# Will this change to a Trainium2 kernel pass its check?

The kernel runs 3 model parts in a row (commandr, nemotron, minicpmd) on the 8 cores of one Trainium2 chip. It is written with Tile and Bass and kept as a source tree under src/, which a build step joins into one file. The check builds it, runs it in the instruction-level simulator with the race detector on, and compares the outputs with a reference. The source before the change passes.

## The change

~~~diff
--- a/src/commandr/attention.py
+++ b/src/commandr/attention.py
@@ -13,7 +13,7 @@
         self.s, self.e = {}, {}
     def scores(self, i, heads, n):
         q, keys = self.qkv.qT, (i + 1) * P
-        s = self.k.bank(n, "scores")
+        s = self.k.bank("scores", at=n)
         for x, h in enumerate(heads):
             accumulate(self.k, s[:, x * keys : (x + 1) * keys], [(q[:, h, token_tile(i)], self.qkv.kT[:, :keys])])
         self.s[i, heads[0]] = s[:, : len(heads) * keys].rearrange("p (h k) -> p h k", h=len(heads))
@@ -44,7 +44,7 @@
         k, v = self.k, self.qkv.v
         if not hasattr(self, "mix"):
             self.mix = k.tile("mix", [P, HEADS, T])
-        o = k.bank(n, "weigh")
+        o = k.bank("weigh", at=n)
         for i in range(TT):
             accumulate(k, o[:, token_tile(i)], [(v[:, j, :], self.pT[:, h, block_of(i, j), :]) for j in range(i + 1)])
         copy = k.act.copy if h % 2 == 0 else k.dve.tensor_copy
--- a/src/commandr/mlp.py
+++ b/src/commandr/mlp.py
@@ -5,13 +5,11 @@
 class Mlp:
     def __init__(self, k, norm):
         self.k, self.norm, self.acc = k, norm, {}
-    def gate_bank(self, m):
-        return 2 + m % 2
     def project(self, kind, m, c0=0, c1=KC, alloc=True):
         group = group_of(m)
         col, per = (m - GROUPS[group][0]) * P, KC // PARTS[group]
         if alloc and c0 == 0:
-            self.acc[kind, m] = self.k.bank(self.gate_bank(m) if kind == "g" else 7, kind)
+            self.acc[kind, m] = self.k.bank(kind, i=m)
         return accumulate(
             self.k, self.acc[kind, m][:, :T],
             [(self.k.w[kind, group, c // per][:, c % per, col : col + P], self.norm.hT[c // 8][:, c % 8, :])
@@ -30,8 +28,8 @@
         self.k.dve.tensor_tensor(hid_out, self.s_s[:], u[:], op=ALU.mult)
     def hidden(self, m, hid_out, scale=False):
         k, group, norm = self.k, group_of(m), self.norm
-        gate = self.acc["g", m] = k.bank(self.gate_bank(m), "g")
-        up = self.acc["u", m] = k.bank(6 + (m + 1) % 2, "u")
+        gate = self.acc["g", m] = k.bank("g", i=m)
+        up = self.acc["u", m] = k.bank("u", i=m)
         g_s, s_s, u_s = (self.scratch(name) for name in ("g_s", "s_s", "u_s"))
         w = {kind: [k.w[kind, group, part][:] for part in range(PARTS[group])] for kind in "gu"}
         hT = [t[:] for t in norm.hT]
--- a/src/commandr/norm.py
+++ b/src/commandr/norm.py
@@ -24,14 +24,14 @@
         self.g_rows = k.tile("g_rows", [KG, D // KG])
         k.stream.rows(k.act, self.g_rows[:], k.ins["g_a"][:].rearrange("(b f) -> b f", b=KG))
     def spread_gain(self, n):
-        self.g_turned = self.k.bank(n, "gain", (P, 8, KG), BF16)
+        self.g_turned = self.k.bank("gain", (P, 8, KG), BF16, at=n)
         columns_of_rows(self.k, self.g_turned, self.g_rows, 8)
     def keep_gain(self):
         turned = self.g_turned[:].rearrange("p c b -> p b c")
         self.k.act.copy(self.g_f[:], turned)
         self.k.dve.tensor_copy(self.g[:], turned.unsqueeze(3).to_broadcast([P, KG, 8, RUN]))
     def warm_up(self, n, count, on=None):
-        keep_warm(self.k, count, self.k.bank(n, "warm")[:], on=None if on is None else on[:, :512])
+        keep_warm(self.k, count, self.k.bank("warm", at=n)[:], on=None if on is None else on[:, :512])
     def total(self, i, dve, act):
         k, xt = self.k, self.k.x[i]
         xc = self.xc[i] = k.tile(f"xc{i % 2}", [P, D])
@@ -54,7 +54,7 @@
     def centred(self, i):
         return self.xc[i][:].rearrange("t (b p c) -> t b c p", b=KG, c=8)
     def turn(self, i, b, n):
-        tp = self.tp[i, b] = self.k.bank(n, "xT", (P, 8, P), BF16)
+        tp = self.tp[i, b] = self.k.bank("xT", (P, 8, P), BF16, at=n)
         turn(self.k, [(tp[:, j, :], self.centred(i)[:, b, j, :]) for j in range(8)])
     def turn_dve(self, i, b):
         xT, xv = self.k.tile("xT", [P, 8, P]), self.centred(i)
@@ -81,7 +81,7 @@
     def split(self):
         self.spread.split(self.rstd[:])
     def broadcast(self, n):
-        bc = self.k.bank(n, "rstd_bc")
+        bc = self.k.bank("rstd_bc", at=n)
         self.spread.spread(bc[:, :T])
         self.k.dve.tensor_copy(self.rstd_bc[:], bc[:, :T])
     def take_power(self):
--- a/src/commandr/output.py
+++ b/src/commandr/output.py
@@ -12,8 +12,8 @@
         self.k, self.wino = k, wino
         self.all, self.sent = {}, {}
     def open(self):
-        self.wino.open_banks(OWN, ((0, 1), (4, 5)))
-        self.acc = self.k.bank(3, "mix2")
+        self.wino.open_banks(OWN)
+        self.acc = self.k.bank("mix2")
     def pairs(self, h, i, cols=slice(0, NO), cores=range(N_CORES)):
         return [(self.all[h][:, r, token_tile(i)], self.k.wo[h][:, r, cols]) for r in cores]
     def readers(self, h, instructions):
@@ -39,7 +39,6 @@
     def keep(self):
         self.x_mix = self.k.tile("x_mix", [P, NO], F32)
         self.k.dve.tensor_tensor(self.x_mix[:], self.acc[:], self.k.xres["xres2"][:, 0, :], op=ALU.add)
-LAST_BANKS = {2: (2, 3), 3: (6, 7), 4: (0, 1), 5: (2, 4)}
 class Down:
     def __init__(self, k, wino, mix):
         self.k, self.wino, self.mix = k, wino, mix
@@ -57,7 +56,7 @@
         return [self.wino.banks[g, i][:] for i in range(2)]
     def first_tiles_theirs(self, ready, behind):
         k, wino = self.k, self.wino
-        wino.open_banks(PARTNER, ((2, 3), (6, 7)))
+        wino.open_banks(PARTNER)
         self.common = k.tile("common_sums", [P, 3, HALF_N], F32)
         self.rest = k.tile("rest", [P, 2, 2, HALF_N], F32)
         sent = [k.tile(f"sent{g}", [P, 2, 2, HALF_N]) for g in PARTNER]
@@ -115,7 +114,7 @@
         return [(self.hid_all[m][:, r, token_tile(2)], self.k.wd[m][:, r, cols]) for m in range(FC) for r in range(DIE)]
     def last_tile_theirs(self, n):
         k, (_, first, width) = self.k, PIECES[n]
-        acc = k.bank(LAST_BANKS[n][0], f"theirs{n}")
+        acc = k.bank("theirs", i=n)
         sent, out = k.tile(f"sent{n}", [P, 1, width]), acc[:, :width]
         pairs = self.last_tile(slice(first, first + width))
         sum_and_store(k, f"their_piece{n}", [(pairs, out, lambda: k.dve.tensor_copy(sent[:, 0], out))], [acc],
@@ -124,7 +123,7 @@
     def finish(self, n, got):
         k, (_, first, width) = self.k, PIECES[n]
         rest = self.mix.x_mix[:, first : first + width]
-        acc = k.bank(LAST_BANKS[n][1], f"piece{n}")
+        acc = k.bank("piece", i=n)
         own, out = k.tile(f"fin_own{n}", [P, 1, width]), acc[:, :width]
         pairs = self.last_tile(slice(NO + first, NO + first + width))
         sum_and_store(
--- a/src/commandr/pair.py
+++ b/src/commandr/pair.py
@@ -2,7 +2,6 @@
 from src.common.base import ACT, ALU, F32, P
 from src.commandr.config import T
 HALF_T = T // 2
-PAIR_BANKS = {"g": (0, 1, 3, 4), "u": (5, 6, 2, 7)}
 PAIR_PLACES = {1: (0, 0), 6: (0, 1), 2: (1, 0), 3: (1, 1), 5: (2, 0), 4: (2, 1), 7: (3, 0)}
 class Pair:
     def __init__(self, k, norm):
@@ -29,7 +28,7 @@
         seven.form(self.k, "T", [self.weights(kind)])
     def half(self, kind, out=None):
         k, rstd = self.k, self.norm.rstd_bc
-        banks = [k.bank(b, f"pair_{kind}") for b in PAIR_BANKS[kind]]
+        banks = k.space.all_banks(f"pair_{kind}")
         product = lambda n: banks[PAIR_PLACES[n][0]][:, HALF_T * PAIR_PLACES[n][1] : HALF_T * (PAIR_PLACES[n][1] + 1)]
         scratch = k.tile("pair_scratch", [P, 4, HALF_T], F32)
         value = k.tile(f"pair_{kind}", [P, 2, 2, HALF_T], F32)
--- a/src/commandr/plan.py
+++ b/src/commandr/plan.py
@@ -1,4 +1,4 @@
-from src.common.arena import SMALL_END, family, in_kb
+from src.common.arena import SMALL_END, Plan, family, in_kb
 from src.common.base import KB
 _SMALL = 198.5
 _PLACES = {
@@ -28,4 +28,11 @@
            | family("fin", 0, 0, 38, 40.25, 42.5, 44.5) | family("fin_own", 28, 29, 182.5, 182.78125, 183.0625, 183.3125))
 PLACES = in_kb(_PLACES | _PIECES)
 SMALL = (int(_SMALL * KB) + 768, SMALL_END)
+BANKS = {
+    "q": (0, 2, 4), "kv": (1, 3, 5),
+    "g": (2, 3), "u": (7, 6), "pair_g": (0, 1, 3, 4), "pair_u": (5, 6, 2, 7),
+    "products0": (2, 3), "products1": (6, 7), "products2": (0, 1), "products3": (4, 5), "mix2": (3,),
+    "theirs": (0, 2, 2, 6), "piece": (1, 4, 3, 7),
+}
+PLAN = Plan(PLACES, SMALL, BANKS)
 
--- a/src/commandr/products.py
+++ b/src/commandr/products.py
@@ -1,7 +1,6 @@
 from src.common import seven
 from src.common.base import N_CORES, P
 from src.commandr.config import FC, NO, token_tile
-GROUPS_N = 4
 GROUP_N = NO // 2
 HALF_N = GROUP_N // 2
 PARTNER, OWN = (0, 1), (2, 3)
@@ -11,10 +10,9 @@
 class Products:
     def __init__(self, k):
         self.k, self.s, self.t, self.banks = k, {}, {}, {}
-    def open_banks(self, groups, numbers):
-        for g, pair in zip(groups, numbers):
-            for i in range(2):
-                self.banks[g, i] = self.k.bank(pair[i], f"products{g}")
+    def open_banks(self, groups):
+        for g in groups:
+            self.banks[g, 0], self.banks[g, 1] = self.k.space.all_banks(f"products{g}")
     def product(self, g, n):
         i, k = {2: (0, 0), 3: (0, 1), 1: (0, 2), 6: (0, 3), 4: (1, 0), 5: (1, 2), 7: (1, 3)}[n]
         return self.banks[g, i][:, HALF_N * k : HALF_N * (k + 1)]
--- a/src/commandr/qkv.py
+++ b/src/commandr/qkv.py
@@ -17,14 +17,14 @@
         return self.norm.hT[g][:, c, token_tile(i)]
     def project_kv(self, i, g, k=True, v=True):
         if (i, "kv") not in self.acc:
-            self.acc[i, "kv"] = self.k.bank(2 * i + 1, "kv")
+            self.acc[i, "kv"] = self.k.bank("kv", i=i)
         part = slice(0 if k else 1, 2 if v else 1)
         accumulate(self.k, self.acc[i, "kv"][:, part.start * P : part.stop * P],
                    [(self.activations(i, g, c), self.k.wkv[g][:, part, c, :]) for c in range(8)],
                    first=k and g == 0, last=v and g == KG - 1)
     def project_q(self, i, g, c0=0, c1=8):
         if (i, "q") not in self.acc:
-            self.acc[i, "q"] = self.k.bank(2 * i, "q")
+            self.acc[i, "q"] = self.k.bank("q", i=i)
         accumulate(self.k, self.acc[i, "q"][:],
                    [(self.activations(i, g, c), self.k.wq[g][c // 4][:, c % 4, :]) for c in range(c0, c1)],
                    first=g + c0 == 0, last=g == KG - 1 and c1 == 8)
@@ -55,7 +55,7 @@
             k.dve.tensor_tensor(rot[:, h0 : h0 + n, :], a[:, :n].rearrange("p h i e -> p h (i e)"),
                                 b[:, :n].rearrange("p h i e -> p h (i e)"), op=ALU.add)
     def transpose(self, i, n):
-        tp = self.k.bank(n, "rotT", (P, HEADS + 1, P), BF16)
+        tp = self.k.bank("rotT", (P, HEADS + 1, P), BF16, at=n)
         turn(self.k, [(tp[:, h, :], self.rot[i][:, h, :]) for h in (HEADS, *range(HEADS))])
         self.k.act.copy(self.kT[:, token_tile(i)], tp[:, HEADS, :])
         self.k.dve.tensor_copy(self.qT[:, :, token_tile(i)], tp[:, :HEADS, :])
--- a/src/commandr/schedule.py
+++ b/src/commandr/schedule.py
@@ -8,12 +8,12 @@
 from src.commandr.norm import Norm
 from src.commandr.output import Collect, Down, Mix
 from src.commandr.pair import Pair
-from src.commandr.plan import PLACES, SMALL
+from src.commandr.plan import PLAN
 from src.commandr.products import Products
 from src.commandr.qkv import Qkv
 class Commandr(Layer):
     def __init__(self, program, out):
-        super().__init__(program, "commandr", PLACES, SMALL, out)
+        super().__init__(program, "commandr", PLAN, out)
         self.x, self.w, self.wkv, self.wq, self.wo, self.wd, self.xres = [None] * TT, {}, {}, {}, {}, {}, {}
         self.norm = Norm(self)
         self.qkv = Qkv(self, self.norm)
@@ -54,7 +54,7 @@
         mlp.hidden(2, self.own[0][:], scale=True)
         for h, n in zip(HEAD_LIST, (0, 1, 4, 5)):
             att.weigh(h, n)
-        self.last_ex = Exchange(self, self.gathered([5, 6]), sems=(0, 0), stream="b", count_own=1)
+        self.last_ex = Exchange(self, self.gathered([5, 6]), sems=(0, 0), stream="last hidden", count_own=1)
         for h in HEAD_LIST:
             self.mix.sent[h] = self.ex.gather(2 + h, att.mix[:, h, :])
         self.ex.to_die([2 + HEADS], [self.own[0][:]])
@@ -114,7 +114,7 @@
         down.sums(2)
     def first_tiles_theirs(self):
         self.last_ex.own_sends_out()
-        self.fin = Collect(self, stream="c")
+        self.fin = Collect(self, stream="output")
         for n, sent in enumerate(self.down.first_tiles_theirs(ready=3, behind=(1, 1, 1, 1, 0, 0, 0))):
             self.fin.ex.to_partner(n, sent)
         self.fin.ex.close()
--- a/src/common/arena.py
+++ b/src/common/arena.py
@@ -1,5 +1,6 @@
 from collections import deque
 from math import prod
+from typing import NamedTuple
 from concourse import mybir
 from src.common.base import BF16, F32, KB, P
 SBUF_BYTES = 212736
@@ -17,16 +18,18 @@
     return {f"{name}{n}": at for n, at in enumerate(places)}
 def in_kb(places):
     return {name: int(kb * KB) for name, kb in places.items()}
+class Plan(NamedTuple):
+    places: dict
+    small: tuple
+    banks: dict
 class Arena:
     def __init__(self, ctx, tc):
         self.sbuf = ctx.enter_context(tc.sbuf_pool(name="arena", bufs=1))
         self.psum = ctx.enter_context(tc.psum_pool(name="banks", bufs=1))
-    def space(self, owner, places, small):
-        return Space(self, owner, places, small)
 class Space:
-    def __init__(self, arena, owner, places, small):
-        self.arena, self.owner, self.places = arena, owner, dict(places)
-        self.next, self.end = small
+    def __init__(self, arena, owner, plan):
+        self.arena, self.owner, self.places, self.banks = arena, owner, dict(plan.places), plan.banks
+        self.next, self.end = plan.small
     def tile(self, name, shape, dtype=BF16):
         size = prod(shape[1:]) * mybir.dt.size(dtype)
         if name not in self.places:
@@ -37,11 +40,14 @@
         assert at % ALIGN == 0 and at + size <= SBUF_BYTES, f"{self.owner}: {name} at {at}, {size} bytes"
         key = f"{self.owner}_{name}"
         return self.arena.sbuf.tile(list(shape), dtype, name=key, tag=key, offset=at)
-    def bank(self, n, name, shape=(P, 512), dtype=F32):
+    def bank(self, name, shape=(P, 512), dtype=F32, i=0, at=None):
+        n = self.banks[name][i % len(self.banks[name])] if at is None else at
         key = f"{self.owner}_{name}"
         return self.arena.psum.tile(list(shape), dtype, name=key, tag=f"bank{n}_{key}", offset=n * BANK_BYTES)
-    def turns(self, *banks):
-        return Turns(self, banks)
+    def all_banks(self, name):
+        return [self.bank(name, i=i) for i in range(len(self.banks[name]))]
+    def turns(self, name):
+        return Turns(self, self.banks[name])
 class Turns:
     def __init__(self, space, banks):
         self.space, self.free, self.kept = space, deque(banks), {}
@@ -51,7 +57,7 @@
             self.kept[name] = n
         else:
             self.free.append(n)
-        return self.space.bank(n, name, shape, dtype)
+        return self.space.bank(name, shape, dtype, at=n)
     def drop(self, name):
         self.free.append(self.kept.pop(name))
 
--- a/src/common/constants.py
+++ b/src/common/constants.py
@@ -1,8 +1,8 @@
-from src.common.arena import SBUF_BYTES, SMALL_END
-from src.common.base import ALU, BF16, F32, P
+from src.common.arena import SBUF_BYTES, SMALL_END, Plan, Space
+from src.common.base import ALU, F32, P
 class Constants:
     def __init__(self, arena, nc):
-        space = arena.space("shared", {}, (SMALL_END, SBUF_BYTES))
+        space = Space(arena, "shared", Plan({}, (SMALL_END, SBUF_BYTES), {}))
         self.zero = space.tile("zero", [P, 512])
         nc.vector.memset(self.zero[:], 0.0)
         self.ident = space.tile("ident", [P, P])
--- a/src/common/norms.py
+++ b/src/common/norms.py
@@ -32,7 +32,7 @@
         n = r.shape[0]
         k.pe.matmul(out, lhsT=k.c.ones[0:n, 0 : out.shape[0]], rhs=r, start=i == 0, stop=i == len(rows) - 1,
                     skip_group_check=True)
-def spread_by_diagonals(k, name, values, bank):
+def spread_by_diagonals(k, name, values, i=0):
     rows, n, tiles = values.shape
     columns = n * tiles
     parts = k.tile(f"{name}_parts", [rows, 2, columns])
@@ -40,7 +40,7 @@
     blocks = k.tile(name, [rows, 2, columns, rows])
     for i in range(2):
         diagonals(k, blocks[:, i], parts[:, i])
-    out = k.bank(bank, "spread")[:, 0 : columns * rows]
+    out = k.bank("spread", i=i)[:, 0 : columns * rows]
     spread(k, out, *(blocks[:, i].rearrange("t s i -> t (s i)") for i in range(2)))
     return out.rearrange("p (s t) -> p s t", s=n)
 class SpreadByRows:
@@ -57,7 +57,7 @@
         split(self.k.pool, values, [self.terms[:, s, :] for s in range(n)], self.k.tile("left", [rows, tiles], F32)[:])
     def rows(self, bank):
         rows, n, tiles = self.shape
-        turned = self.k.bank(bank, "rows", (n * tiles, rows), BF16)
+        turned = self.k.bank("rows", (n * tiles, rows), BF16, at=bank)
         turn(self.k, [(turned[:], self.terms[:].rearrange("p s i -> p (s i)"))])
         self.row_terms = self.k.tile("rows", [n * tiles, tiles, rows])
         for j in range(tiles):
--- a/src/common/program.py
+++ b/src/common/program.py
@@ -1,4 +1,4 @@
-from src.common.arena import Arena
+from src.common.arena import Arena, Space
 from src.common.constants import Constants
 from src.common.matmul import keep_warm
 from src.common.order import Pipeline, Section
@@ -12,13 +12,13 @@
         self.pipe = Pipeline(tc)
         self.ranks = {}
 class Layer:
-    def __init__(self, program, name, places, small, out):
+    def __init__(self, program, name, plan, out):
         self.program, self.name, self.out = program, name, out
         self.tc, self.nc, self.stream, self.c = program.tc, program.nc, program.stream, program.constants
         nc = self.nc
         self.pe, self.dve, self.act, self.pool, self.sp = nc.tensor, nc.vector, nc.scalar, nc.gpsimd, nc.sync
         self.ins = {k[len(name) + 1 :]: v for k, v in program.ins.items() if k.startswith(name + "_")}
-        self.space = program.arena.space(name, places, small)
+        self.space = Space(program.arena, name, plan)
         self.tile, self.bank = self.space.tile, self.space.bank
     def rank(self, engine):
         ranks = self.program.ranks
@@ -30,5 +30,5 @@
     def load(self, name, loads, **policy):
         self.stream.issue(f"{self.name}_{name}", loads, **policy)
     def keep_warm(self, n, bank):
-        keep_warm(self, n, self.bank(bank, "warm")[:])
+        keep_warm(self, n, self.bank("warm", at=bank)[:])
 
--- a/src/minicpmd/plan.py
+++ b/src/minicpmd/plan.py
@@ -1,4 +1,4 @@
-from src.common.arena import SMALL_END, family, in_kb, run
+from src.common.arena import SMALL_END, Plan, family, in_kb, run
 from src.common.base import KB
 _TILE = 3.125
 _KB = {
@@ -27,4 +27,6 @@
     ("row_t", 1344), ("x1_f32", 1280), ("x1_hi", 640), ("x1_lo", 640), ("hid", 1600), ("silu", 800), ("up", 800),
     ("hid_t0", 1600), ("hid_t1", 1600), ("wd_sb", 640), ("y", 640))
 SMALL = (int(198.5 * KB), SMALL_END)
+BANKS = {"tp": (0, 1, 2, 3), "st": (4, 5, 6, 7)}
+PLAN = Plan(PLACES, SMALL, BANKS)
 
--- a/src/minicpmd/schedule.py
+++ b/src/minicpmd/schedule.py
@@ -6,11 +6,11 @@
 from src.minicpmd import ffn, loads, outproj, qproj, tables
 from src.minicpmd.attention import attention
 from src.minicpmd.config import B, BL, CR, E, H, HID_TILES, KT_D, KVC, OC, XD
-from src.minicpmd.plan import PLACES, SMALL
+from src.minicpmd.plan import PLAN
 class Minicpmd(Layer):
     def __init__(self, program, out):
-        super().__init__(program, "minicpmd", PLACES, SMALL, out)
-        self.tp, self.st = self.space.turns(0, 1, 2, 3), self.space.turns(4, 5, 6, 7)
+        super().__init__(program, "minicpmd", PLAN, out)
+        self.tp, self.st = self.space.turns("tp"), self.space.turns("st")
     def open_hand_over(self):
         self.x = self.tile("x", [B + 2, XD])
         return self.x[0:B, :]
--- a/src/nemotron/attention.py
+++ b/src/nemotron/attention.py
@@ -23,7 +23,7 @@
     k.vT = k.tile("vT", [P, T])
     k.uv_v = fix_mean(k, "v", k.vT[:])
 def value_rows(k):
-    pt = k.bank(0, "v", (P, 1024), BF16)
+    pt = k.bank("v_rows", (P, 1024), BF16)
     turn(k, [(pt[0:TT, c * HEAD : (c + 1) * HEAD], k.vT[:, c * TT : (c + 1) * TT]) for c in range(2)])
     k.vr = k.tile("vr", [TT, 2, HEAD])
     for c in range(2):
@@ -42,7 +42,7 @@
         self.k.dve.tensor_tensor(self.qcs[:], self.z[:].unsqueeze(1).to_broadcast([P, 2, T]), self.k.tab[:], op=ALU.mult)
     def mask(self):
         k = self.k
-        self.s = k.bank(5 + self.g, "s")
+        self.s = k.bank("scores", i=self.g)
         mask = k.mask[:].rearrange("t i r -> t (i r)")
         accumulate(k, self.s[0:TT, 0 : 3 * TT], [(k.c.ident[0:TT, 0:TT], mask)], last=False)
     def scores(self):
@@ -66,7 +66,7 @@
         self.pd = self.tile("pd", [TT, 2, TT])
         diagonals(k, self.pd[:], self.rows.inv[:])
     def transpose(self):
-        self.pt = self.k.bank(1 + self.g, "pT")
+        self.pt = self.k.bank("pT", i=self.g)
         for i in range(3):
             sl = slice(i * TT, (i + 1) * TT)
             accumulate(self.k, self.pt[0:TT, sl], [(self.pe[:, sl], self.pd[:, min(i, 1)])], first=i == 0)
@@ -75,7 +75,7 @@
         self.k.act.copy(self.pT[:], self.pt[0:TT, 0 : 3 * TT])
     def values(self):
         k = self.k
-        self.mx = k.bank((4, 0, 1)[self.g], "mx")
+        self.mx = k.bank("mix", i=self.g)
         accumulate(k, self.mx[:, 0:T], [(k.vr[:, 0, :], self.pT[:, 0 : 2 * TT])], last=False)
         accumulate(k, self.mx[:, TT:T], [(k.vr[:, 1, :], self.pT[:, 2 * TT : 3 * TT])], first=False)
     def store(self):
--- a/src/nemotron/ffn.py
+++ b/src/nemotron/ffn.py
@@ -13,7 +13,7 @@
     return [(k.wu[m][c // 2][:, c % 2, u * P : (u + 1) * P], k.x1_all[m][:, c, :]) for c in cores]
 LAST_CORES = 6
 def start_up(k):
-    k.up_bank = [k.bank(i, "up") for i in (2, 3, 4, 0, 1)]
+    k.up_bank = k.space.all_banks("up")
     k.up = [k.up_bank[u // 2][:, 256 * (u % 2) : 256 * (u % 2) + NX] for u in range(NU)]
     for m in range(NM):
         for c in range(N_CORES if m < NM - 1 else LAST_CORES):
@@ -58,19 +58,19 @@
     s, m = divmod(o, NM)
     return k.dve.scalar_tensor_tensor(k.part[i][:, o - PIECES[i][0], :], k.x1T[:, m, tokens_of(i)], k.own[:, s : s + 1],
                                       acc, op0=ALU.mult, op1=ALU.add)
-DOWN_BANKS = (5, 6, 7, 2, 3, 4)
 def first_tiles(k):
-    tiles = range(len(DOWN_BANKS))
-    accs = [k.bank(DOWN_BANKS[o], "dn") for o in tiles]
+    accs = k.space.all_banks("down")
     for u in range(NU):
-        for o in tiles:
-            accumulate(k, accs[o][:, 0:T], down_pairs(k, o, [u]), first=u == 0, last=u == NU - 1)
-    for o in tiles:
-        store_partial(k, 0, o, accs[o][:, 0:T])
+        for o, acc in enumerate(accs):
+            accumulate(k, acc[:, 0:T], down_pairs(k, o, [u]), first=u == 0, last=u == NU - 1)
+    for o, acc in enumerate(accs):
+        store_partial(k, 0, o, acc[:, 0:T])
+    return len(accs)
 def output_tiles(k, i, outputs):
     tokens = tokens_of(i)
-    turns = [(o + 8 * (i == 3)) % len(DOWN_BANKS) for o in outputs]
-    banks = {turn: k.bank(DOWN_BANKS[turn], "dn") for turn in dict.fromkeys(turns)}
+    depth = len(k.space.banks["down"])
+    turns = [(o + 8 * (i == 3)) % depth for o in outputs]
+    banks = {turn: k.bank("down", i=turn) for turn in dict.fromkeys(turns)}
     weights = list({id(t): t[:] for o in outputs for t, _ in k.wd[o]}.values())
     def job(o, turn):
         acc = banks[turn][:, 0 : tokens.stop - tokens.start]
@@ -81,7 +81,7 @@
     k.ex.scatter(i, k.part[i][:], "R p S f -> S p R f", counted=True)
 def reduce_partials(k, i):
     n = len(PIECES[i][1])
-    red = k.bank(i % 2, "red")
+    red = k.bank("reduced", i=i)
     for r in range(N_CORES):
         for a in range(n):
             accumulate(k, red[0:TT, a * P : (a + 1) * P], [(k.part_all[i][:, r, a * TT : (a + 1) * TT], k.c.ident[:])],
--- a/src/nemotron/plan.py
+++ b/src/nemotron/plan.py
@@ -1,4 +1,4 @@
-from src.common.arena import SMALL_END, family, in_kb
+from src.common.arena import SMALL_END, Plan, family, in_kb
 from src.common.base import KB
 _KB = {
     "x": 64,
@@ -24,4 +24,11 @@
 }
 PLACES = in_kb(_KB) | {name: _ATTENTION + at for name, at in _OVER_X.items()}
 SMALL = (int(198.5 * KB), SMALL_END)
+BANKS = {
+    "gain": (5,), "tables": (4,), "hT": (5, 6, 7), "spread": (6, 7), "acc": (0, 1, 2, 3), "v": (4,),
+    "v_rows": (0,), "scores": (5, 6, 7), "pT": (1, 2, 3), "mix": (4, 0, 1), "x1": (5, 6, 7), "stats": (5,),
+    "up": (2, 3, 4, 0, 1), "down": (5, 6, 7, 2, 3, 4),
+    "reduced": (0, 1),
+}
+PLAN = Plan(PLACES, SMALL, BANKS)
 
--- a/src/nemotron/qkv.py
+++ b/src/nemotron/qkv.py
@@ -4,7 +4,7 @@
 from src.common.transposes import columns_of_rows, copy_scaled, turn_by_matmul
 from src.nemotron.config import BLOCK, EPS, HEAD, JL, NB, NX, T, TT, sender_of
 def gain_columns(k):
-    pa = k.bank(5, "gain", (P, JL, 16), BF16)
+    pa = k.bank("gain", (P, JL, 16), BF16)
     columns_of_rows(k, pa, k.rows_a, JL)
     k.ga = k.tile("ga", [P, JL, 2 * NB], F32)
     k.dve.tensor_copy(k.ga[:], pa[:, :, 0 : 2 * NB])
@@ -17,7 +17,7 @@
     return k.x[:, a, first : first + BLOCK]
 def half_block(k, i):
     b, half = divmod(i, 2)
-    pt = k.bank(5 + i % 3, "hT")
+    pt = k.bank("hT", i=i)
     for s in range(2):
         for a in range(2):
             o = s * T + a * TT
@@ -40,8 +40,8 @@
     k.dve.tensor_scalar(k.ln[:, 0, :], mv[:, :, 0], -1.0, None, op0=ALU.mult)
     k.dve.tensor_tensor(k.ln[:, 1, :], ve[:], k.ln[:, 2, :], op=ALU.mult)
 def tables(k):
-    a = spread_by_diagonals(k, "ln_d", k.ln[:, 0:2, :], 6)
-    b = spread_by_diagonals(k, "ln_e", k.ln[:, 2:3, :], 7)
+    a = spread_by_diagonals(k, "ln_d", k.ln[:, 0:2, :])
+    b = spread_by_diagonals(k, "ln_e", k.ln[:, 2:3, :], i=1)
     k.nmean, k.std, k.rstd = (k.tile(name, [P, T], F32) for name in ("ln_nmean", "ln_std", "ln_rstd"))
     k.act.copy(k.rstd[:], b[:, 0])
     k.act.copy(k.nmean[:], a[:, 0])
@@ -63,7 +63,7 @@
                    first=b == 0, last=b == NB - 1)
 def norm_and_project(k):
     k.ln_st = k.tile("ln_st", [TT, 2, NB, 6], F32)
-    k.acc = {name: k.bank(i, name) for i, name in enumerate(("k", "q0", "q1", "q2"))}
+    k.acc = dict(zip(("k", "q0", "q1", "q2"), k.space.all_banks("acc")))
     for b in range(NB):
         if b < 3:
             block_stats(k, 2 * b)
@@ -76,7 +76,7 @@
             tables(k)
         qkv_block(k, b)
 def project_v(k):
-    k.acc["v"] = k.bank(4, "v")
+    k.acc["v"] = k.bank("v")
     for b in range(NB):
         qkv_block(k, b, ("v",))
 def take_uv(k, names):
--- a/src/nemotron/schedule.py
+++ b/src/nemotron/schedule.py
@@ -4,11 +4,11 @@
 from src.common.program import Layer
 from src.nemotron import ffn, loads, qkv, tables, wo
 from src.nemotron.attention import attention
-from src.nemotron.config import BLOCK, D, NB, NM, NU, NX, PIECES, QH, T, TT
-from src.nemotron.plan import PLACES, SMALL
+from src.nemotron.config import BLOCK, NB, NM, NU, NX, QH, T, TT
+from src.nemotron.plan import PLAN
 class Nemotron(Layer):
     def __init__(self, program, out):
-        super().__init__(program, "nemotron", PLACES, SMALL, out)
+        super().__init__(program, "nemotron", PLAN, out)
         self.wk, self.wq, self.wu, self.wd = [], [], [], []
     def early_tables(self):
         self.load("gain", loads.gain_rows(self))
@@ -18,7 +18,7 @@
         tables.repeat_rope_rows(self)
     def open_hand_over(self, parts):
         self.x = self.tile("x", [TT, 2, N_CORES * BLOCK])
-        self.ex = Exchange(self, [self.x[:]], stream="d", count_own=1)
+        self.ex = Exchange(self, [self.x[:]], stream="hand-over", count_own=1)
         x = self.x[:].rearrange("t a (r p f) -> t a r p f", r=N_CORES, p=parts)
         return HandOver(self.ex, 0, [x[:, :, :, p, :] for p in range(parts)], T)
     def first_loads(self):
@@ -41,7 +41,7 @@
         self.act.preload_act_table_set(LN_EXP_TABLES)
         tables.own_tokens(self)
         qkv.gain_columns(self)
-        tables.rope_and_gain_tables(self, bank=4)
+        tables.rope_and_gain_tables(self)
         self.mix_all = [self.tile(f"mix_all{g}", [P, N_CORES, T]) for g in range(QH)]
         self.x1_all = [self.tile(f"x1_all{m}", [P, N_CORES, NX]) for m in range(NM)]
         self.st_all = self.tile("st_all", [TT, N_CORES, 4], F32)
@@ -77,8 +77,7 @@
             ffn.finish_up(self, i)
             ffn.relu2(self, i)
     def ffn_down(self):
-        ffn.first_tiles(self)
-        ffn.output_tiles(self, 0, range(len(ffn.DOWN_BANKS), 8))
+        ffn.output_tiles(self, 0, range(ffn.first_tiles(self), 8))
         ffn.exchange_partials(self, 0)
         ffn.output_tiles(self, 1, range(8, 16))
         ffn.exchange_partials(self, 1)
--- a/src/nemotron/tables.py
+++ b/src/nemotron/tables.py
@@ -32,8 +32,8 @@
     k.rope_rep = k.tile("rope_rep", [48, 4, 2, 2, ROT])
     for s in range(2):
         k.pool.tensor_copy(k.rope_rep[:, :, s], k.rope_raw[:, s].unsqueeze(2).to_broadcast([48, 4, 2, ROT]))
-def rope_and_gain_tables(k, bank):
-    pt = k.bank(bank, "tables", (P, 1024), BF16)
+def rope_and_gain_tables(k):
+    pt = k.bank("tables", (P, 1024), BF16)
     turn(k, [(pt[:, 48 * a : 48 * a + 48], k.rope_rep[:, a].rearrange("p s d i -> p (s d i)")) for a in range(4)])
     turn(k, [(pt[:, T : T + 48], k.rows_m[:])])
     cs = k.tile("rope_cs", [P, T], F32)
--- a/src/nemotron/wo.py
+++ b/src/nemotron/wo.py
@@ -6,7 +6,7 @@
 def send_mix(k, g):
     k.ex.gather(g, k.mixT[:, g, :], gate=g == QH - 1)
 def residual(k):
-    k.x1 = [k.bank(5 + m, "x1") for m in range(NM)]
+    k.x1 = k.space.all_banks("x1")
     for m in range(NM):
         for a in range(2):
             turn_by_matmul(k, k.x1[m][:, a * TT : (a + 1) * TT], k.xo[:, a, m * P : (m + 1) * P], first=a == 0, last=False)
@@ -19,7 +19,7 @@
     k.act.copy(k.x1T[:, m, :], k.x1[m][:, 0:T])
     k.act.activation(k.x1sq[:, m, :], k.x1T[:, m, :], ACT.Square)
 def send_stats(k):
-    st, first = k.bank(5, "st"), True
+    st, first = k.bank("stats"), True
     for m in range(NM):
         for a in range(2):
             for s, x in enumerate((k.x1T, k.x1sq)):
@@ -39,5 +39,5 @@
     k.dve.tensor_scalar(ve[:], ve[:], 0.0, EPS, op0=ALU.max, op1=ALU.add)
     root_by_pow(k, val[:, 1, :], ve[:])
     k.bc = k.tile("ln2_bc", [P, 2, T], F32)
-    k.act.copy(k.bc[:], spread_by_diagonals(k, "ln2_d", val[:], 6))
+    k.act.copy(k.bc[:], spread_by_diagonals(k, "ln2_d", val[:]))
 
~~~

## Review

The change moves bank numbers into plan tables. In spread_by_diagonals the new parameter i seems to share its name with a loop variable. Which lines hold every caller of that function, every bank user of nemotron and each stream name given to Exchange?

~~~text
$ grep -rnE 'spread_by_diagonals|\.bank\(|stream=|project\("|\.project\(|TT = |T = |T, TT|all_banks' src
src/nemotron/config.py:3:T = 192
src/nemotron/config.py:4:TT = 96
src/nemotron/config.py:9:ROT = 32
src/nemotron/schedule.py:7:from src.nemotron.config import BLOCK, D, NB, NM, NU, NX, PIECES, QH, T, TT
src/nemotron/schedule.py:21:        self.ex = Exchange(self, [self.x[:]], stream="d", count_own=1)
src/nemotron/schedule.py:60:        self.x1T = self.tile("x1T", [P, NM, T], F32)
src/nemotron/tables.py:7:from src.nemotron.config import BLOCK, DC, MASKED, NM, ROT, SCALE, T, TT, sender_of
src/nemotron/tables.py:36:    pt = k.bank(bank, "tables", (P, 1024), BF16)
src/nemotron/attention.py:6:from src.nemotron.config import HEAD, QH, T, TT
src/nemotron/attention.py:23:    k.vT = k.tile("vT", [P, T])
src/nemotron/attention.py:26:    pt = k.bank(0, "v", (P, 1024), BF16)
src/nemotron/attention.py:45:        self.s = k.bank(5 + self.g, "s")
src/nemotron/attention.py:69:        self.pt = self.k.bank(1 + self.g, "pT")
src/nemotron/attention.py:74:        self.pT = self.tile("pT", [TT, 3 * TT])
src/nemotron/attention.py:78:        self.mx = k.bank((4, 0, 1)[self.g], "mx")
src/nemotron/attention.py:86:    k.mixT = k.tile("mixT", [P, QH, T])
src/nemotron/attention.py:94:    h[0].project()
src/nemotron/attention.py:99:    h[1].project()
src/nemotron/attention.py:105:    h[2].project()
src/nemotron/ffn.py:6:from src.nemotron.config import NM, NU, NX, PIECES, T, TT
src/nemotron/ffn.py:16:    k.up_bank = [k.bank(i, "up") for i in (2, 3, 4, 0, 1)]
src/nemotron/ffn.py:64:    accs = [k.bank(DOWN_BANKS[o], "dn") for o in tiles]
src/nemotron/ffn.py:73:    banks = {turn: k.bank(DOWN_BANKS[turn], "dn") for turn in dict.fromkeys(turns)}
src/nemotron/ffn.py:84:    red = k.bank(i % 2, "red")
src/nemotron/wo.py:3:from src.common.norms import root_by_pow, spread_by_diagonals
src/nemotron/wo.py:5:from src.nemotron.config import D, EPS, NM, QH, T, TT
src/nemotron/wo.py:9:    k.x1 = [k.bank(5 + m, "x1") for m in range(NM)]
src/nemotron/wo.py:22:    st, first = k.bank(5, "st"), True
src/nemotron/wo.py:42:    k.act.copy(k.bc[:], spread_by_diagonals(k, "ln2_d", val[:], 6))
src/nemotron/qkv.py:3:from src.common.norms import root_by_pow, spread_by_diagonals
src/nemotron/qkv.py:5:from src.nemotron.config import BLOCK, EPS, HEAD, JL, NB, NX, T, TT, sender_of
src/nemotron/qkv.py:7:    pa = k.bank(5, "gain", (P, JL, 16), BF16)
src/nemotron/qkv.py:11:    k.hT = k.tile("hT", [P, NB, JL, NX])
src/nemotron/qkv.py:20:    pt = k.bank(5 + i % 3, "hT")
src/nemotron/qkv.py:43:    a = spread_by_diagonals(k, "ln_d", k.ln[:, 0:2, :], 6)
src/nemotron/qkv.py:44:    b = spread_by_diagonals(k, "ln_e", k.ln[:, 2:3, :], 7)
src/nemotron/qkv.py:66:    k.acc = {name: k.bank(i, name) for i, name in enumerate(("k", "q0", "q1", "q2"))}
src/nemotron/qkv.py:79:    k.acc["v"] = k.bank(4, "v")
src/commandr/products.py:17:                self.banks[g, i] = self.k.bank(pair[i], f"products{g}")
src/commandr/norm.py:5:from src.commandr.config import D, EPS, KG, T, TT, token_tile
(91 lines in all)
~~~

The capped list showed the nemotron callers (qkv.py lines 43 and 44, wo.py line 42) but no Exchange default and the rest of commandr was cut off. Hazards: tiles a and b sharing one bank if the loop rebinds i; x1 in bank 7; theirs2 and theirs5 sharing a tag; renamed streams; odd m of project. What does spread_by_diagonals do with its loops?

~~~text
$ cat -n src/common/norms.py | sed -n '1,75p'
1	from src.common.base import ACT, ALU, BF16, F32, I32
2	from src.common.constants import add_diagonal
3	from src.common.transposes import copy_scaled, diagonals, turn
4	def root_by_exp(k, out, var, scale=1.0, bias=None):
5	    how = {} if bias is None else {"bias": bias[0 : out.shape[0], :]}
6	    k.act.activation(out, var, ACT.Ln, scale=scale, **how)
7	    k.act.activation(out, out, ACT.Exp, scale=-0.5)
8	def square_sum(k, total, x, junk, **how):
9	    k.act.activation(junk, x, ACT.Square, accum_out=total, **how)
10	def newton(k, out, root, var, scratch):
11	    k.dve.tensor_tensor(scratch, root, root, op=ALU.mult)
12	    k.dve.tensor_tensor(scratch, scratch, var, op=ALU.mult)
13	    k.dve.tensor_scalar(scratch, scratch, -0.5, 1.5, op0=ALU.mult, op1=ALU.add)
14	    k.dve.tensor_tensor(out, root, scratch, op=ALU.mult)
15	def root_by_pow(k, out, var):
16	    k.pool.tensor_tensor(out, var, k.c.minus_half[0 : out.shape[0], 0 : out.shape[1]], op=ALU.pow)
17	def split(engine, x, terms, rest=None):
18	    for i, term in enumerate(terms[:-1]):
19	        engine.tensor_copy(term, x)
20	        left = terms[-1] if i == len(terms) - 2 else rest
21	        engine.tensor_tensor(left, x, term, op=ALU.subtract)
22	        x = left
23	EXPONENT, MANTISSA, ONE = 0x7F800000, 0x007FFFFF, 0x3F800000
24	def power_of_two(k, out, x, scratch):
25	    k.dve.tensor_scalar(scratch.bitcast(I32), x.bitcast(I32), EXPONENT, None, op0=ALU.bitwise_and)
26	    k.dve.tensor_copy(out, scratch)
27	def drop_power(k, x):
28	    bits = x.bitcast(I32)
29	    return k.dve.tensor_scalar(bits, bits, MANTISSA, ONE, op0=ALU.bitwise_and, op1=ALU.bitwise_or)
30	def spread(k, out, *rows):
31	    for i, r in enumerate(rows):
32	        n = r.shape[0]
33	        k.pe.matmul(out, lhsT=k.c.ones[0:n, 0 : out.shape[0]], rhs=r, start=i == 0, stop=i == len(rows) - 1,
34	                    skip_group_check=True)
35	def spread_by_diagonals(k, name, values, bank):
36	    rows, n, tiles = values.shape
37	    columns = n * tiles
38	    parts = k.tile(f"{name}_parts", [rows, 2, columns])
39	    split(k.dve, values.rearrange("t s a -> t (s a)"), [parts[:, 0], parts[:, 1]])
40	    blocks = k.tile(name, [rows, 2, columns, rows])
41	    for i in range(2):
42	        diagonals(k, blocks[:, i], parts[:, i])
43	    out = k.bank(bank, "spread")[:, 0 : columns * rows]
44	    spread(k, out, *(blocks[:, i].rearrange("t s i -> t (s i)") for i in range(2)))
45	    return out.rearrange("p (s t) -> p s t", s=n)
46	class SpreadByRows:
47	    TERMS = 3
48	    def __init__(self, k, rows, tiles):
49	        self.k, self.shape = k, (rows, self.TERMS, tiles)
50	        self.pick = k.tile("pick", [self.TERMS * tiles, tiles], F32)
51	        k.pool.memset(self.pick[:], 0.0)
52	        for s in range(self.TERMS):
53	            add_diagonal(k.nc, self.pick[:], tiles * s)
54	    def split(self, values):
55	        rows, n, tiles = self.shape
56	        self.terms = self.k.tile("terms", [rows, n, tiles])
57	        split(self.k.pool, values, [self.terms[:, s, :] for s in range(n)], self.k.tile("left", [rows, tiles], F32)[:])
58	    def rows(self, bank):
59	        rows, n, tiles = self.shape
60	        turned = self.k.bank(bank, "rows", (n * tiles, rows), BF16)
61	        turn(self.k, [(turned[:], self.terms[:].rearrange("p s i -> p (s i)"))])
62	        self.row_terms = self.k.tile("rows", [n * tiles, tiles, rows])
63	        for j in range(tiles):
64	            copy_scaled(self.k, self.row_terms[:, j, :], turned[:], self.pick[:, j : j + 1])
65	    def spread(self, out):
66	        spread(self.k, out, self.row_terms[:].rearrange("q i t -> q (i t)"))
~~~

Open hazard: whether tiles a and b of tables(k) overlap in lifetime if both fall into one bank. Which lines of src/nemotron/qkv.py read a and b, in what order and on which engines, and what else uses banks 5 to 7 around them?

~~~text
$ cat -n src/nemotron/qkv.py | sed -n '15,85p'
15	def block_of_x(k, b, a):
16	    first = sender_of(b) * BLOCK
17	    return k.x[:, a, first : first + BLOCK]
18	def half_block(k, i):
19	    b, half = divmod(i, 2)
20	    pt = k.bank(5 + i % 3, "hT")
21	    for s in range(2):
22	        for a in range(2):
23	            o = s * T + a * TT
24	            turn_by_matmul(k, pt[:, o : o + TT], block_of_x(k, b, a)[:, 2 * half + s :: JL], first=s == 0 and a == 0)
25	    for s in range(2):
26	        j, src = 2 * half + s, pt[:, s * T : (s + 1) * T]
27	        g = k.ga[:, j, b : b + 1]
28	        copy_scaled(k, k.hT[:, b, j, 0:T], src, g, on_act=i not in BY_DVE)
29	def block_stats(k, b):
30	    for a in range(2):
31	        k.dve.bn_stats(k.ln_st[:, a, b, :], block_of_x(k, b, a))
32	def stats(k):
33	    mv = k.tile("ln_mv", [TT, 2, 2], F32)
34	    for a in range(2):
35	        k.dve.bn_aggr(mv[:, a, :], k.ln_st[:, a].rearrange("p c s -> p (c s)"))
36	    k.ln = k.tile("ln_val", [TT, 3, 2], F32)
37	    ve = k.tile("ln_ve", [TT, 2], F32)
38	    k.dve.tensor_scalar(ve[:], mv[:, :, 1], EPS, None, op0=ALU.add)
39	    root_by_pow(k, k.ln[:, 2, :], ve[:])
40	    k.dve.tensor_scalar(k.ln[:, 0, :], mv[:, :, 0], -1.0, None, op0=ALU.mult)
41	    k.dve.tensor_tensor(k.ln[:, 1, :], ve[:], k.ln[:, 2, :], op=ALU.mult)
42	def tables(k):
43	    a = spread_by_diagonals(k, "ln_d", k.ln[:, 0:2, :], 6)
44	    b = spread_by_diagonals(k, "ln_e", k.ln[:, 2:3, :], 7)
45	    k.nmean, k.std, k.rstd = (k.tile(name, [P, T], F32) for name in ("ln_nmean", "ln_std", "ln_rstd"))
46	    k.act.copy(k.rstd[:], b[:, 0])
47	    k.act.copy(k.nmean[:], a[:, 0])
48	    k.act.copy(k.std[:], a[:, 1])
49	    k.tab = k.tile("rope_tab", [P, 2, T], F32)
50	    k.kcos, k.ksin = (k.tile(name, [64, T], F32) for name in ("kcos", "ksin"))
51	    k.pool.tensor_tensor(k.kcos[:], k.kcos_f[:], k.rstd[0:64, :], op=ALU.mult)
52	    k.pool.tensor_tensor(k.ksin[:], k.ksin_f[:], k.rstd[0:64, :], op=ALU.mult)
53	def scale_query_table(k):
54	    k.dve.tensor_tensor(k.tab[:], k.tab_f[:], k.rstd[:].unsqueeze(1).to_broadcast([P, 2, T]), op=ALU.mult)
55	def qkv_block(k, b, names=("k", "q0", "q1", "q2")):
56	    for name in names:
57	        if name[0] == "q":
58	            g = int(name[1])
59	            w = k.wq[b][:, :, g * HEAD : (g + 1) * HEAD]
60	        else:
61	            w = k.wk[b][:] if name == "k" else k.wv[b]
62	        accumulate(k, k.acc[name][:, 0:NX], [(w[:, j, :], k.hT[:, b, j, :]) for j in range(JL)],
63	                   first=b == 0, last=b == NB - 1)
64	def norm_and_project(k):
65	    k.ln_st = k.tile("ln_st", [TT, 2, NB, 6], F32)
66	    k.acc = {name: k.bank(i, name) for i, name in enumerate(("k", "q0", "q1", "q2"))}
67	    for b in range(NB):
68	        if b < 3:
69	            block_stats(k, 2 * b)
70	            block_stats(k, 2 * b + 1)
71	        for i in range(4 * b, min(4 * b + 4, 2 * NB)):
72	            half_block(k, i)
73	        if b == 2:
74	            stats(k)
75	        if b == NB - 1:
76	            tables(k)
77	        qkv_block(k, b)
78	def project_v(k):
79	    k.acc["v"] = k.bank(4, "v")
80	    for b in range(NB):
81	        qkv_block(k, b, ("v",))
82	def take_uv(k, names):
83	    for name in names:
84	        k.uv[name] = k.tile(f"uv_{name}", [P, 2], F32)
85	        k.act.copy(k.uv[name][:], k.acc[name][:, T:NX])
~~~

Line 41 of norms.py loops with i, so the new bank("spread", i=i) after it gets i=1 and (6, 7)[1] = 7 in each of three cases; qkv.py lines 46 and 47 read b, then a, both then in bank 7. What does lib/ do when a tag with bufs=1 is allocated again while the earlier tile is still to be read?

~~~text
$ grep -rnE '[Dd]eadlock|stale|[Rr]eleased|release_|overlap|wait.*slot|slot.*wait' lib/concourse
(library or docs, not printed)
~~~

The deciding point is still how a pool treats two tiles of one tag and one offset. Which pages of docs/ speak of tags, bufs, offsets and a tile read after its slot has been given to a later tile?

~~~text
$ grep -rnE 'bufs|offset=|[Dd]eadlock|releas|stale' docs
(library or docs, not printed)
~~~

The grep in docs/ pointed to docs/trainium-docs/programming-models/02-tile.md on shared slots and hand-placed tiles; the grep in lib/ pointed to DeadlockException in lib/concourse/tile_scheduler.py. What do these lines say of when a tile releases its slot and of a read after it?

~~~text
$ cat -n docs/trainium-docs/programming-models/02-tile.md | sed -n '24,100p'
(library or docs, not printed)
~~~

For tiles placed with offset=, the docs page holds back the first write to one until the older tiles on the same bytes are out of use, and it has the compile stop at an instruction that reads one such tile and writes the other. So b waits for the Act copies of a, and the open point is whether Act may run those before the copy of b. How does src/common/order.py fix engine order?

~~~text
$ cat -n src/common/order.py | sed -n '1,80p'
1	class Pipeline:
2	    def __init__(self, tc):
3	        self.sems = [tc.alloc_semaphore(f"pipe_{e}") for e in ("pe", "dve", "act")]
4	class Counter:
5	    def __init__(self, sem, done):
6	        self.sem, self.done, self.n = sem, done, 0
7	    def add(self, instruction):
8	        instruction.then_inc(self.sem, 1)
9	        self.n += 1
10	        return self.n
11	    def hold(self, engine, n=None):
12	        engine.wait_ge(self.sem, self.n if n is None else n)
13	    def frees(self, *tiles, at=None):
14	        self.done.setdefault((self.sem, at or self.n), []).extend(tiles)
15	class Section:
16	    def __init__(self, k, name):
17	        self.done = {}
18	        self.pe, self.dve, self.act = (Counter(sem, self.done) for sem in k.program.pipe.sems)
19	        self.guard = k.tc.tile_critical(name=f"{k.name}_{name}", done=self.done)
20	    def __enter__(self):
21	        self.guard.__enter__()
22	        return self
23	    def __exit__(self, *error):
24	        for counter in (self.pe, self.dve, self.act):
25	            if counter.n:
26	                counter.frees()
27	        return self.guard.__exit__(*error)
28	def drop_wait(k, readers, send, reason):
29	    for i in readers:
30	        k.tc.declare_no_dep(i.ins, send.ins, reason=reason)
31	def await_tiles(engine, *tiles):
32	    return engine.keepalive_nop([engine.lower_ap(t[:]) for t in tiles])
~~~

The open point is whether the scheduler keeps program order on an engine. Where does docs/trainium-docs/programming-models/02-tile.md speak of scheduling order, priority, manual_schedule, slot waits and the deadlock report?

~~~text
$ grep -rnE 'manual_schedule|[Dd]eadlock|program order|priority|last use|slot' docs/trainium-docs/programming-models/02-tile.md
(library or docs, not printed)
~~~

02-tile.md, lines 110, 184 and 206, gives the default as ready-first and manual_schedule as written order, with a compile stop where the one release of a pool slot stands later on the engine of the instruction that needs that slot. Does src open manual_schedule, for which engines, and where is tables called; what are the stream names?

~~~text
$ grep -rnE 'manual_schedule|EngineType|stream: |stream=|stream\]|norm_and_project|project_kv\(|\.project\("|self\.project\(|\.turns\(|NB = |NB, |range\(NB' src
src/main.py:16:        ctx.enter_context(tc.manual_schedule())
src/nemotron/config.py:13:NB, JL = 6, 4
src/nemotron/schedule.py:7:from src.nemotron.config import BLOCK, D, NB, NM, NU, NX, PIECES, QH, T, TT
src/nemotron/schedule.py:21:        self.ex = Exchange(self, [self.x[:]], stream="d", count_own=1)
src/nemotron/schedule.py:26:        self.load("front", [x for b in range(NB) for x in loads.keys_queries(self, b)] + loads.values(self),
src/nemotron/schedule.py:50:        qkv.norm_and_project(self)
src/nemotron/loads.py:4:from src.nemotron.config import BLOCK, FFC, NB, NM, QH
src/nemotron/loads.py:6:    k.rows_a = t = k.tile("ga_rows", [2 * NB, BLOCK])
src/nemotron/loads.py:7:    return [Load(t, k.ins[name][:].rearrange("(b f) -> b f", b=NB), t[s * NB : (s + 1) * NB, :])
src/nemotron/qkv.py:5:from src.nemotron.config import BLOCK, EPS, HEAD, JL, NB, NX, T, TT, sender_of
src/nemotron/qkv.py:11:    k.hT = k.tile("hT", [P, NB, JL, NX])
src/nemotron/qkv.py:64:def norm_and_project(k):
src/nemotron/qkv.py:65:    k.ln_st = k.tile("ln_st", [TT, 2, NB, 6], F32)
src/nemotron/qkv.py:67:    for b in range(NB):
src/nemotron/qkv.py:80:    for b in range(NB):
src/commandr/output.py:145:        self.ex = Exchange(k, [t[:] for t in self.got] + self.home.dests(), sems=sems, stream=stream, count_own=2)
src/commandr/schedule.py:34:        mlp.project("g", 0, 0, 20)
src/commandr/schedule.py:37:        mlp.project("g", 0, 20, 28)
src/commandr/schedule.py:43:        mlp.project("g", 0, 28, 32)
src/commandr/schedule.py:46:        mlp.project("u", 0)
src/commandr/schedule.py:57:        self.last_ex = Exchange(self, self.gathered([5, 6]), sems=(0, 0), stream="b", count_own=1)
src/commandr/schedule.py:117:        self.fin = Collect(self, stream="c")
src/commandr/mlp.py:46:                    last = self.project(kind, m, 8 * b, 8 * b + 8, alloc=False)
src/commandr/front.py:31:    qkv.project_kv(0, 0, v=False)
src/commandr/front.py:33:    qkv.project_kv(0, 0, k=False)
src/commandr/front.py:44:    qkv.project_kv(1, 0)
src/commandr/front.py:64:    qkv.project_kv(0, 3, v=False)
src/commandr/front.py:65:    qkv.project_kv(1, 3, v=False)
src/commandr/front.py:67:    qkv.project_kv(0, 3, k=False)
src/commandr/front.py:82:    qkv.project_kv(1, 3, k=False)
src/commandr/front.py:93:    qkv.project_kv(2, 2)
src/commandr/qkv.py:18:    def project_kv(self, i, g, k=True, v=True):
src/commandr/qkv.py:32:        self.project_kv(i, g)
src/commandr/qkv.py:36:            self.project_kv(i, g)
src/common/base.py:8:ET = mybir.EngineType
src/common/exchange.py:8:    def __init__(self, k, dests, sems=None, stream=None, count_own=0):
src/common/exchange.py:15:            replica_groups=ALL, shared_outs=self.dests, sems=len(self.left) + count_own, stream=stream))
src/minicpmd/schedule.py:13:        self.tp, self.st = self.space.turns(0, 1, 2, 3), self.space.turns(4, 5, 6, 7)
~~~

main.py line 16 opens manual_schedule with no engines listed, schedule.py line 50 calls norm_and_project, and mlp.project("u") has m=0, bank 7 as before; exchange.py line 15 hands stream to tc.collective. Open: could a renamed stream be refused ahead of scheduling? Which lib/ lines check or use a stream name?

~~~text
$ grep -rnE 'stream: (str|int|object|Any|Hashable)|stream is (not )?None|\bstreams?\b.*(raise|assert|isinstance|identifier|name)|\bstream\}|stream\]|stream!r' lib/concourse/tile.py
(library or docs, not printed)
~~~

The manual_schedule of main.py line 16 is the open point: does its region enclose the nemotron layer and the copies of tables(k), or does it end before them?

~~~text
$ cat -n src/main.py | sed -n '1,60p'
1	from contextlib import ExitStack
2	from src.common.program import Program
3	from src.commandr.config import input_shard_spec as spec_commandr
4	from src.commandr.schedule import Commandr
5	from src.minicpmd.config import input_shard_spec as spec_minicpmd
6	from src.minicpmd.schedule import Minicpmd
7	from src.nemotron.config import input_shard_spec as spec_nemotron
8	from src.nemotron.schedule import Nemotron
9	from src.schedule import run
10	def input_shard_spec():
11	    layers = (("commandr", spec_commandr), ("nemotron", spec_nemotron), ("minicpmd", spec_minicpmd))
12	    return {f"{name}_{k}": v for name, spec in layers for k, v in spec().items()}
13	def tile_stack_commandr_nemotron_minicpmd_kernel(tc, ins, outs):
14	    with ExitStack() as ctx:
15	        program = Program(ctx, tc, ins, outs)
16	        ctx.enter_context(tc.manual_schedule())
17	        run(Commandr(program, outs[0]), Nemotron(program, outs[1]), Minicpmd(program, outs[2]))
~~~

tile.py declares stream as Hashable (lines 1856 to 2331 in places), so text names are taken, and main.py lines 16 and 17 put the three layers inside manual_schedule. Left is whether Tile, rather than wait, rejects or ends a tile that is used after its tag was allocated again. What do tile.py and its neighbours say of releases?

~~~text
$ grep -rnE 'after (it was|its|being) release|last use|last user|use.after.(free|release)|release_inst|Deadlock detected|needs a (pool )?slot|already released|evict' lib/concourse
(library or docs, not printed)
~~~

The last lines showed where the scheduler forms the text of a found deadlock (tile_scheduler.py line 145), but not whether Tile ends a replaced tile early. For tiles placed with offset=, 02-tile.md holds back the first write to one until the older tiles on the same bytes are out of use. Open: the tag shared by pieces 2 and 5, and all other commandr and minicpmd tables. Does the check stop at the cycle in tables(k)?

## Verdict

1. The change replaces the bank argument of spread_by_diagonals by a parameter i. Line 41 of src/common/norms.py loops with i too, so at the bank request i is 1. With "spread": (6, 7), the bank is 7 whatever the caller gives.
2. Before, tables(k) put a in bank 6 and b in bank 7 (src/nemotron/qkv.py lines 43 and 44). Now both are in bank 7 under one tag, in a pool with bufs=1.
3. Act copies b at line 46, then a at lines 47 and 48. src/main.py line 16 opens manual_schedule for every engine, so Act keeps that order.
4. By 02-tile.md, the first write of b, the PE matmul at norms.py line 33, waits for the last use of a, line 48. That copy stands behind line 46, which needs the matmul of b. The waits close a cycle between PE and Act. The page names a compile stop for a slot whose one release stands later on the same engine; here two engines take part, so the stop is inferred.
5. Weighed against: a bad read, if Tile ended a at the second request. The page speaks of waits, but no library line read excludes it.
6. Stream names: tile.py takes any Hashable, so a refusal is unlikely. mlp.project("u") has m=0, bank 7 as before.
7. Still open: "theirs" for n=2 and n=5 now shares a tag in bank 2 (output.py not read), ln2_d moves to bank 7 beside x1, and the other tables were compared in the diff alone.

Forecast: deadlock.

## The check

~~~text
tile_stack_commandr_nemotron_minicpmd.py: 49 modules, 2789 lines
E   concourse.bass_interp.DeadlockException: Deadlock detected!
E   Tile nemotron_wd2_2_16600 (needed by I-26241, InstRemoteWaitInc from src/common/stream.py:23) is waiting for a slot of tag 'nemotron_wd2_2' (without tag= or offset=, a tile's tag is its name) of pool 'arena' (bufs=1); live tiles on the bytes of that tag's free slots: nemotron_wq5_7990.
E   Tile nemotron_spread_16391 (needed by I-16392, InstMatmult from src/common/norms.py:33) is waiting for a slot of tag 'bank7_nemotron_spread' of pool 'banks' (bufs=1); all of that tag's slots are held by nemotron_spread_16382.
E   If the tiles on a line above must be live at the same time, raise bufs= for their tag or give some of them another tag.
E   If tiles on the same bytes must be live at the same time, give one of them other bytes, for example with offset= or a larger ring window.
Core 0 deadlocked waiting for tile slot nemotron_wd2_2_16600 (space=SB, bytes=786432, tag=Some("nemotron_wd2_2_arena_95")) in I-26241
Core 0 deadlocked waiting for tile slot nemotron_spread_16391 (space=PSUM, bytes=262144, tag=Some("bank7_nemotron_spread_banks_98")) in I-16392
(cores stuck: [0]; every core's waits and its program are in check.log)
1 failed
~~~

## Finding the cause

The check stopped in Tile's scheduler: nemotron_spread_16391 (I-16392, norms.py line 33) waits for bank7_nemotron_spread, held by nemotron_spread_16382, as step 4 of the verdict had it. Which entries of check.log name what the Act engine and the holder of that slot wait for?

~~~text
$ grep -rnE 'spread_16|I-16392|qkv.py:4[3-9]|[Ww]aiting for.*I-163|^E  ' check.log
2:Core 0, ins I-16393, InstMatmult from src/common/norms.py:33 deadlocked waiting for instruction I-16392, InstMatmult from src/common/norms.py:33 to start in instruction I-16393
3:Core 0, ins I-16397, InstTensorCopy from src/nemotron/qkv.py:46 deadlocked waiting for instruction I-16393, InstMatmult from src/common/norms.py:33 to complete in instruction I-16397
4:Core 0, ins I-16398, InstTensorCopy from src/nemotron/qkv.py:47 deadlocked waiting for instruction I-16397, InstTensorCopy from src/nemotron/qkv.py:46 to start in instruction I-16398
5:Core 0, ins I-16399, InstTensorCopy from src/nemotron/qkv.py:48 deadlocked waiting for instruction I-16398, InstTensorCopy from src/nemotron/qkv.py:47 to start in instruction I-16399
6:Core 0, ins I-16403, InstTensorTensor from src/nemotron/qkv.py:51 deadlocked waiting for instruction I-16397, InstTensorCopy from src/nemotron/qkv.py:46 to complete in instruction I-16403
7:Core 0, ins I-16404, InstTensorTensor from src/nemotron/qkv.py:52 deadlocked waiting for instruction I-16397, InstTensorCopy from src/nemotron/qkv.py:46 to complete in instruction I-16404
9:Core 0, ins I-16405, InstMatmult from src/common/matmul.py:4 deadlocked waiting for instruction I-16393, InstMatmult from src/common/norms.py:33 to start in instruction I-16405
34:Core 0, ins I-16442, InstMatmult from src/common/matmul.py:4 deadlocked waiting for instruction I-16392, InstMatmult from src/common/norms.py:33 to start in instruction I-16442
60:Core 0, ins I-16469, InstTensorCopy from src/nemotron/qkv.py:85 deadlocked waiting for instruction I-16399, InstTensorCopy from src/nemotron/qkv.py:48 to start in instruction I-16469
67:Core 0, ins I-16477, InstTensorScalarPtr from src/nemotron/qkv.py:88 deadlocked waiting for instruction I-16398, InstTensorCopy from src/nemotron/qkv.py:47 to complete in instruction I-16477
72:Core 0, ins I-16478, InstTensorScalarPtr from src/nemotron/qkv.py:91 deadlocked waiting for instruction I-16399, InstTensorCopy from src/nemotron/qkv.py:48 to complete in instruction I-16478
73:Core 0, ins I-16479, InstTensorTensor from src/nemotron/qkv.py:54 deadlocked waiting for instruction I-16397, InstTensorCopy from src/nemotron/qkv.py:46 to complete in instruction I-16479
79:Core 0, ins I-16485, InstTensorTensor from src/nemotron/attention.py:16 deadlocked waiting for instruction I-16397, InstTensorCopy from src/nemotron/qkv.py:46 to complete in instruction I-16485
96:Core 0, ins I-16494, InstTensorScalarPtr from src/nemotron/qkv.py:88 deadlocked waiting for instruction I-16398, InstTensorCopy from src/nemotron/qkv.py:47 to complete in instruction I-16494
102:Core 0, ins I-16495, InstTensorScalarPtr from src/nemotron/qkv.py:91 deadlocked waiting for instruction I-16399, InstTensorCopy from src/nemotron/qkv.py:48 to complete in instruction I-16495
[cut]
~~~

The open point is the text of spread_by_diagonals as it now stands in src/: is i taken as a parameter and rebound by the loop before the bank request?

~~~text
$ cat -n src/common/norms.py | sed -n '30,46p'
30	def spread(k, out, *rows):
31	    for i, r in enumerate(rows):
32	        n = r.shape[0]
33	        k.pe.matmul(out, lhsT=k.c.ones[0:n, 0 : out.shape[0]], rhs=r, start=i == 0, stop=i == len(rows) - 1,
34	                    skip_group_check=True)
35	def spread_by_diagonals(k, name, values, i=0):
36	    rows, n, tiles = values.shape
37	    columns = n * tiles
38	    parts = k.tile(f"{name}_parts", [rows, 2, columns])
39	    split(k.dve, values.rearrange("t s a -> t (s a)"), [parts[:, 0], parts[:, 1]])
40	    blocks = k.tile(name, [rows, 2, columns, rows])
41	    for i in range(2):
42	        diagonals(k, blocks[:, i], parts[:, i])
43	    out = k.bank("spread", i=i)[:, 0 : columns * rows]
44	    spread(k, out, *(blocks[:, i].rearrange("t s i -> t (s i)") for i in range(2)))
45	    return out.rearrange("p (s t) -> p s t", s=n)
46	class SpreadByRows:
~~~

The hazard left open in step 7 of the verdict is taken up: pieces 2 and 5 of "theirs" now share one tag in bank 2. Which lines of src/commandr/output.py write and read these banks, and does either outlive the next request?

~~~text
$ cat -n src/commandr/output.py | sed -n '84,150p'
84	                self.recombine(s, g, halves(sent[g][:]))
85	                s.dve.frees(sent[g][:], *self.banks(g))
86	            s.dve.frees(self.common[:], self.rest[:])
87	        return [t[:].rearrange("p i j n -> p i (j n)") for t in sent]
88	    def first_tiles_ours(self, got):
89	        k, wino, xres = self.k, self.wino, self.k.xres["xres01"]
90	        base = k.tile("base", [P, 2, 2, GROUP_N], F32)
91	        own = [k.tile(f"fin_own{n}", [P, 2, 2, HALF_N]) for n in range(2)]
92	        for n in range(len(OWN)):
93	            x = xres[:, :2, GROUP_N * n : GROUP_N * (n + 1)]
94	            k.dve.tensor_tensor(base[:, n], x, got[n][:], op=ALU.add)
95	        with k.section("ours") as s:
96	            for n, g in enumerate(OWN):
97	                for m in range(FC):
98	                    last = self.products(m, g)
99	                    if n:
100	                        s.pe.add(last)
101	                        s.pe.frees(*wino.used("hid", [m]))
102	                if not n:
103	                    s.pe.add(last)
104	            s.pe.frees(*self.operands())
105	            for n, g in enumerate(OWN):
106	                for e in (k.act, k.dve):
107	                    s.pe.hold(e, s.pe.n if n else 1)
108	                b = base[:, n].rearrange("p i (j n) -> p i j n", j=2)
109	                self.recombine(s, g, halves(own[n][:]), halves(b))
110	                s.dve.frees(own[n][:], *self.banks(g))
111	            s.dve.frees(self.common[:], self.rest[:], base[:])
112	        return [t[:].rearrange("p i j n -> p i (j n)") for t in own]
113	    def last_tile(self, cols):
114	        return [(self.hid_all[m][:, r, token_tile(2)], self.k.wd[m][:, r, cols]) for m in range(FC) for r in range(DIE)]
115	    def last_tile_theirs(self, n):
116	        k, (_, first, width) = self.k, PIECES[n]
117	        acc = k.bank("theirs", i=n)
118	        sent, out = k.tile(f"sent{n}", [P, 1, width]), acc[:, :width]
119	        pairs = self.last_tile(slice(first, first + width))
120	        sum_and_store(k, f"their_piece{n}", [(pairs, out, lambda: k.dve.tensor_copy(sent[:, 0], out))], [acc],
121	                      self.operands(), [sent[:]])
122	        return sent[:]
123	    def finish(self, n, got):
124	        k, (_, first, width) = self.k, PIECES[n]
125	        rest = self.mix.x_mix[:, first : first + width]
126	        acc = k.bank("piece", i=n)
127	        own, out = k.tile(f"fin_own{n}", [P, 1, width]), acc[:, :width]
128	        pairs = self.last_tile(slice(NO + first, NO + first + width))
129	        sum_and_store(
130	            k, f"piece{n}", [(pairs, out, lambda: k.dve.tensor_tensor(own[:, 0], out, rest, op=ALU.add))], [acc],
131	            self.operands(), [own[:], self.mix.x_mix[:], got[:]],
132	            before=lambda: k.dve.tensor_tensor(rest, rest, got[:, 0], op=ALU.add))
133	        return own[:]
134	class Collect:
135	    def __init__(self, k, stream):
136	        self.got = [k.tile(f"got{n}", [P, tiles, width]) for n, (tiles, _, width) in enumerate(PIECES)]
137	        out, pieces = k.out[:, :].rearrange("(i t) (c n) -> i t c n", t=P, n=NO), []
138	        for n, (tiles, c0, width) in enumerate(PIECES):
139	            landing = k.nc.dram_tensor(f"{k.name}_landing{n}", [N_CORES, P, tiles, width], self.got[n].dtype) if tiles == 2 else (
140	                k.tile(f"fin{n}", [P, N_CORES, width]))
141	            pieces.append((landing, [out[i][:, :, c0 : c0 + width] for i in ((0, 1) if tiles == 2 else (2,))]))
142	        self.home = Home(pieces, block_of=lambda rank: 2 * (rank % DIE) + rank // DIE)
143	        sems = [0, 1, 2, 3, 4, 4, *range(5, 5 + len(pieces))]
144	        self.ex = Exchange(k, [t[:] for t in self.got] + self.home.dests(), sems=sems, stream=stream, count_own=2)
145	        self.home.open(self.ex, len(self.got))
146	    def collect(self, ns, blocks):
147	        self.home.send(ns, blocks, last=ns[-1] == len(PIECES) - 1)
~~~

The log shows the ring: I-16392 waits for the slot, I-16393 for I-16392, the copy at qkv.py line 46 for I-16393, lines 47 and 48 behind it. norms.py lines 35, 41 and 43 show i rebound. output.py lines 117 to 122 show each "theirs" accumulator confined to its own sum_and_store. Does the check pass once the loop has its own name?

Tile nemotron_spread_16391 (I-16392, norms.py line 33) waits for tag bank7_nemotron_spread, held by nemotron_spread_16382. The change made i the parameter of spread_by_diagonals (line 35) and of the bank request (line 43), while the loop at line 41 rebinds i and leaves 1. So a and b of tables(k) both get bank 7 of (6, 7). I-16393 stands behind I-16392 on PE; the copy of b at qkv.py line 46 waits for I-16393; lines 47 and 48, the copies that free a, wait behind line 46 under manual_schedule. The slot is never freed. The wait of nemotron_wd2_2 for the bytes of nemotron_wq5 likely follows from the stopped projections.

~~~diff
--- a/src/common/norms.py
+++ b/src/common/norms.py
@@ -38,8 +38,8 @@
     parts = k.tile(f"{name}_parts", [rows, 2, columns])
     split(k.dve, values.rearrange("t s a -> t (s a)"), [parts[:, 0], parts[:, 1]])
     blocks = k.tile(name, [rows, 2, columns, rows])
-    for i in range(2):
-        diagonals(k, blocks[:, i], parts[:, i])
+    for part in range(2):
+        diagonals(k, blocks[:, part], parts[:, part])
     out = k.bank("spread", i=i)[:, 0 : columns * rows]
     spread(k, out, *(blocks[:, i].rearrange("t s i -> t (s i)") for i in range(2)))
     return out.rearrange("p (s t) -> p s t", s=n)
~~~

The build likely orders the kernel and the check likely passes: ln_d and ln2_d return to bank 6 and ln_e to bank 7, so the copy of b no longer needs the slot of a. The wait for nemotron_wd2_2 likely goes too.

~~~text
tile_stack_commandr_nemotron_minicpmd.py: 49 modules, 2789 lines
Relative error of output 0 in the simulator: 5.560e-03
Relative error of output 1 in the simulator: 8.346e-03
Relative error of output 2 in the simulator: 8.626e-03
1 passed
~~~

## Why

In src/common/norms.py the change gave spread_by_diagonals a parameter i, but the loop at line 41 rebinds i and leaves it at 1 before the bank request at line 43. With "spread": (6, 7), tiles a and b of tables(k) in src/nemotron/qkv.py both got bank 7 under one tag. The matmul I-16392 for b waited for the slot held by nemotron_spread_16382; the copy of b at line 46 waited for I-16393, behind I-16392, and the copies of a at lines 47 and 48 waited behind line 46. Tile's scheduler reported this deadlock at the build. Renaming the loop variable, with no other edit, made the check pass.

With b copied before a, the build with both tiles in bank 7 deadlocked, while a in bank 6 and b in bank 7 passed.

Read before the verdict: src/common/norms.py:1-75, src/nemotron/qkv.py:15-85, docs/trainium-docs/programming-models/02-tile.md:24-100, src/common/order.py:1-80, src/main.py:1-60.
